# Will this change to a Trainium2 kernel pass its check?

The kernel runs 3 model parts in a row (tinystar, lstm, stablelm) on the 8 cores of one Trainium2 chip. It is written with Tile and Bass and kept as a source tree under src/, which a build step joins into one file. The check builds it, runs it in the instruction-level simulator with the race detector on, and compares the outputs with a reference. The source before the change passes.

## The change

~~~diff
--- a/src/duet.py
+++ b/src/duet.py
@@ -32,7 +32,7 @@
             s.done(s.pe, self.c.ident)
         return piece
     def by_step(self, n):
-        return lambda s: s.give(("inputs", n // 2), s.dve, cell.by_step(s, s.dve, self.ls, n // 2, n % 2))
+        return lambda s: s.give(("inputs", n // 2, n % 2), s.dve, cell.by_step(s, s.dve, self.ls, n // 2, n % 2))
     def own_inputs(self, i):
         def piece(s):
             s.sp.wait(s.dve, s.dve.n)
@@ -65,14 +65,14 @@
     def spread(self, g):
         return lambda s: self.decode.spread(s, g)
     def pieces(self):
-        low, high = (0, 1), (2, 3)
+        one = lambda n: self.drive(n // 2, range(4), (n % 2,))
         return (
-            (self.second_drive, self.by_step(2), self.by_step(3), self.own_inputs(0), self.turn(2), self.late(3), self.drive(1, low), self.turn(2)),
-            (self.drive(1, high), self.by_step(4), self.by_step(5), self.own_inputs(1), self.columns, self.late(3), self.drive(2, low)),
-            (self.product(0), self.drive(2, (2,)), self.first_rows, self.by_step(6), self.by_step(7), self.turn(2), self.late(3),
-             self.drive(2, (3,)), self.turned_rows(0), self.turn(3), self.warm(4)),
-            (self.drive(3, (0, 1, 2)), self.turn(1), self.statistics, self.late(3), self.own_inputs(2)),
-            (self.drive(3, (3,)), self.turn(3), self.late(3), self.own_inputs(3), self.own_columns, self.qkv(0), self.turn(1), self.warm(2)),
+            (self.second_drive, self.by_step(2), self.by_step(3), self.own_inputs(0), self.turn(2), self.late(3), one(2), self.turn(2)),
+            (one(3), self.by_step(4), self.turn(1), self.columns, self.late(3), self.own_inputs(1), one(4)),
+            (self.product(0), self.drive(2, (0, 1), (1,)), self.first_rows, self.by_step(5), self.turn(2), self.late(3), self.drive(2, (2, 3), (1,)),
+             self.turned_rows(0), self.turn(2), self.warm(4)),
+            (self.statistics, self.by_step(6), self.late(3), self.own_inputs(2), one(6)),
+            (self.by_step(7), self.turn(3), self.late(3), self.own_inputs(3), self.own_columns, self.qkv(0), one(7), self.turn(2)),
             (self.turn(4), self.late(4), self.qkv(1), self.turn(1), self.rotate, self.turn(1), self.warm(4)),
             (self.product(1), self.queries, self.decode.prepare, self.late(4), self.turn(4), self.scores(0), self.turned_rows(1), self.rows(0)),
             (self.late(4), self.product(2), self.exp, self.turn(4), self.scores(1), self.weigh(0), self.scores(2), self.rows(1), self.weigh(1),
@@ -83,7 +83,7 @@
         inputs = lambda n: lambda: start.send_inputs(ls, self.exchange, n)
         rows = lambda i: lambda: self.outputs.rows(self.exchange, ls, i)
         tokens = lambda: self.outputs.tokens(self.exchange, ls)
-        return ((inputs(4), inputs(5)), (inputs(6), inputs(7)), (lambda: gather(sl.x[:], ls.first[:]),), (), (rows(0),), (), (rows(1),),
+        return ((inputs(4),), (inputs(5), inputs(6)), (lambda: gather(sl.x[:], ls.first[:]), inputs(7)), (), (rows(0),), (), (rows(1),),
                 (rows(2), tokens))
     def run(self, outputs):
         self.outputs = outputs
@@ -98,16 +98,15 @@
             self.stream.pump(s, 2)
             self.keys.turn(s, 4)
         for n, (pieces, sends) in enumerate(zip(self.pieces(), self.sends())):
-            steps.run(lanes, arena, c, ls, n, self.exchange, pieces, sends)
+            steps.run(lanes, arena, c, ls, n, self.exchange, pieces, sends, n < 2)
             if n == 3:
                 norm.power(lanes, c, sl, self.exchange.cc.last_trigger)
                 with Section(lanes, "centre") as s:
                     heads.turned(s, arena, c, sl)
         self.mix()
+        outputs.rows(self.exchange, ls, 3)
         for half in range(2):
             self.exchange.gather(sl.mixall[half][:].rearrange("p r u b -> p r (u b)"), sl.mixt[half][:].rearrange("p u b -> p (u b)"))
-            if half == 0:
-                outputs.rows(self.exchange, ls, 3)
         outputs.store_tokens()
         for i in range(4):
             outputs.store_rows(i)
--- a/src/lstm/cell.py
+++ b/src/lstm/cell.py
@@ -16,12 +16,12 @@
     return n
 def drive(s, arena, c, p, i, quarters, steps=(0, 1)):
     nc = s.lanes.nc
-    s.claim(s.pe, ("inputs", i), ("gates", i % 2))
+    s.claim(s.pe, *(("inputs", i, t) for t in steps), ("gates", i % 2))
     for q in quarters:
         for t in steps:
             out = gate(arena, i, t, q)
             for k in range(FT):
-                nc.tensor.matmul(out, lhsT=p.w_in[:, k, q * P:(q + 1) * P], rhs=p.xs[i][:, t, k, :], start=i > 0 and q == IN and k == 0, stop=False,
+                nc.tensor.matmul(out, lhsT=p.w_in[:, k, q * P:(q + 1) * P], rhs=p.xs[i][:, t, k, :], start=i > 0 and t == 0 and q in (IN, OUT) and k == 0, stop=False,
                                  skip_group_check=True)
             last = nc.tensor.matmul(out, lhsT=p.b_in[:, q * P:(q + 1) * P], rhs=c.ones[:, 0:SEQS], start=False, stop=False, skip_group_check=True)
     s.pe.mark(last)
--- a/src/lstm/steps.py
+++ b/src/lstm/steps.py
@@ -1,6 +1,6 @@
 from src.common.order import Section
 from src.lstm import cell
-def run(lanes, arena, c, p, n, exchange, pieces, after):
+def run(lanes, arena, c, p, n, exchange, pieces, after, hold):
     i, t = divmod(n, 2)
     with Section(lanes, f"step{n}") as s:
         s.early(s.pe, arena.pairs[i % 2])
@@ -22,7 +22,7 @@
         s.sp.wait(s.pe, first)
         for piece in pieces:
             piece(s)
-    exchange.gather(p.state[i][:, t], p.send[t][:])
+    exchange.gather(p.state[i][:, t], p.send[t][:], hold=hold)
     for piece in after:
         piece()
 
~~~

## Review

The diff changes the start flag and the claim keys in drive of src/lstm/cell.py. This look asks how gate places the four quarters in PSUM, what by_step writes, and what the other functions of that file wait for.

~~~text
$ cat -n src/lstm/cell.py | sed -n '1,75p'
1	from src.common import moves
2	from src.common.types import P, Act, Alu
3	from src.lstm.config import CELL, FORGET, FT, IN, KT, OUT, SEQS
4	def gate(arena, i, t, q, n=1):
5	    bank = t if q < OUT else 1 - t
6	    return arena.bank(2 * (i % 2) + bank)[:, q * SEQS:(q + n) * SEQS]
7	def fold(s, p):
8	    both = p.w_in[:, 0:2, :]
9	    s.dve.mark(s.lanes.nc.vector.tensor_tensor(both, both, p.w_in[:, FT:KT, :], Alu.add))
10	    s.hand(s.dve, p.w_in)
11	def by_step(s, lane, p, i, t):
12	    src = p.xt[2 * i + t]
13	    view = src[:].rearrange("p r (f b) -> p f b r", f=FT)
14	    n = moves.copy(s, lane, p.xs[i][:, t].rearrange("p f (b r) -> p f b r", r=8), view)
15	    s.done(lane, p.xs[i], src)
16	    return n
17	def drive(s, arena, c, p, i, quarters, steps=(0, 1)):
18	    nc = s.lanes.nc
19	    s.claim(s.pe, ("inputs", i), ("gates", i % 2))
20	    for q in quarters:
21	        for t in steps:
22	            out = gate(arena, i, t, q)
23	            for k in range(FT):
24	                nc.tensor.matmul(out, lhsT=p.w_in[:, k, q * P:(q + 1) * P], rhs=p.xs[i][:, t, k, :], start=i > 0 and q == IN and k == 0, stop=False,
25	                                 skip_group_check=True)
26	            last = nc.tensor.matmul(out, lhsT=p.b_in[:, q * P:(q + 1) * P], rhs=c.ones[:, 0:SEQS], start=False, stop=False, skip_group_check=True)
27	    s.pe.mark(last)
28	    s.done(s.pe, p.w_in, p.b_in, p.xs[i], c.ones, arena.pairs[i % 2])
29	def back(s, arena, p, i, t, state):
30	    nc, counts = s.lanes.nc, []
31	    for q in range(4):
32	        for k in range(KT):
33	            last = nc.tensor.matmul(gate(arena, i, t, q), lhsT=p.w_back[:, k, q * P:(q + 1) * P], rhs=state[:, k, :],
34	                                    start=i + t == 0 and q in (IN, OUT) and k == 0, stop=k == KT - 1, skip_group_check=True)
35	            if (q, k) in ((IN, 0), (CELL, KT - 1), (OUT, KT - 1)):
36	                counts.append(s.pe.mark(last))
37	    s.done(s.pe, p.w_back, arena.pairs[i % 2])
38	    s.give(p.w_back.name, s.pe)
39	    return counts
40	def advance(s, arena, p, i, t, most, ready):
41	    nc = s.lanes.nc
42	    old, new = p.cell[t], p.cell[1 - t]
43	    flat = p.gate[:].rearrange("p q b -> p (q b)")
44	    s.act.wait(s.pe, most)
45	    sig = s.act.mark(nc.scalar.activation(flat[:, 0:CELL * SEQS], gate(arena, i, t, IN, 2), Act.Sigmoid))
46	    tan = s.act.mark(nc.scalar.activation(p.gate[:, CELL, :], gate(arena, i, t, CELL), Act.Tanh))
47	    s.dve.wait(s.act, sig)
48	    s.dve.mark(nc.vector.tensor_tensor(p.prod[:, 1, :], p.gate[:, FORGET, :], old[:], Alu.mult))
49	    s.dve.wait(s.act, tan)
50	    s.dve.mark(nc.vector.tensor_tensor(p.prod[:, 0, :], p.gate[:, IN, :], p.gate[:, CELL, :], Alu.mult))
51	    s.dve.wait_self()
52	    n = s.dve.mark(nc.vector.tensor_tensor(new[:], p.prod[:, 0, :], p.prod[:, 1, :], Alu.add))
53	    s.act.wait(s.pe, ready)
54	    out = s.act.mark(nc.scalar.activation(p.gate[:, OUT, :], gate(arena, i, t, OUT), Act.Sigmoid))
55	    s.give(("gates", i % 2), s.act, out)
56	    s.done(s.act, arena.pairs[i % 2])
57	    s.act.wait(s.dve, n)
58	    n = s.act.mark(nc.scalar.activation(p.prod[:, 0, :], new[:], Act.Tanh))
59	    s.dve.wait(s.act, n)
60	    s.hand(s.act, p.gate, p.prod, new)
61	    s.dve.mark(nc.vector.tensor_tensor(p.send[t][:], p.gate[:, OUT, :], p.prod[:, 0, :], Alu.mult))
62	    s.hand(s.dve, p.send[t])
63	    s.hand(s.dve, p.gate, p.prod, *p.cell, skip=1)
~~~

For i 2, gate puts t 0 quarters below OUT in bank 0 and its OUT in bank 1, t 1 the reverse. In the new step 2, drive(2, (0, 1), (1,)) stands before by_step(5), which fills xs[2][:, 1] by lines 12 to 14. After the change, drive claims ("inputs", i, t) at line 19. The claim comes from Section, imported in src/lstm/steps.py from src/common/order.py: what does it do with a key not yet given?

~~~text
$ cat -n src/common/order.py | sed -n '1,80p'
1	class Lane:
2	    def __init__(self, engine, sem):
3	        self.engine, self.sem, self.n, self.seen = engine, sem, 0, {}
4	    def mark(self, inst, by=1):
5	        inst.then_inc(self.sem, by)
6	        self.n += by
7	        return self.n
8	    def wait(self, other, n):
9	        if n > self.seen.get(other, 0):
10	            self.engine.wait_ge(other.sem, n)
11	            self.seen[other] = n
12	    def wait_self(self):
13	        self.wait(self, self.n)
14	class Lanes:
15	    def __init__(self, tc, dmas):
16	        nc = tc.nc
17	        self.tc, self.nc = tc, nc
18	        self.spare = [tc.alloc_semaphore(f"dma{i}") for i in range(dmas)]
19	        self.pe = Lane(nc.tensor, tc.alloc_semaphore("lane_pe"))
20	        self.act = Lane(nc.scalar, tc.alloc_semaphore("lane_act"))
21	        self.dve = Lane(nc.vector, tc.alloc_semaphore("lane_dve"))
22	        self.pool = Lane(nc.gpsimd, tc.alloc_semaphore("lane_pool"))
23	        self.sp = Lane(nc.sync, None)
24	        self.dmas = []
25	    def dma(self):
26	        lane = Lane(None, self.spare.pop(0))
27	        self.dmas.append(lane)
28	        return lane
29	class Section:
30	    def __init__(self, lanes, name):
31	        self.lanes, self.name, self.keys, self.credits, self.arrivals = lanes, name, {}, {}, {}
32	        self.ends, self.hands, self.banks = {}, [], {}
33	        self.pe, self.act, self.dve, self.pool, self.sp = lanes.pe, lanes.act, lanes.dve, lanes.pool, lanes.sp
34	    def _all(self):
35	        return [self.pe, self.act, self.dve, self.pool, self.sp, *self.lanes.dmas]
36	    def __enter__(self):
37	        for lane in self._all():
38	            lane.n, lane.seen = 0, {}
39	        self.guard = self.lanes.tc.tile_critical(name=self.name, done=self.keys)
40	        self.guard.__enter__()
41	        return self
42	    def done(self, lane, *tensors):
43	        self.banks.update({(lane, t.name): (lane.n, t) for t in tensors if t.name.startswith("banks")})
44	        self.ends.setdefault(lane, {}).update((t.name, t) for t in tensors if not t.name.startswith("banks"))
45	    def hand(self, lane, *tensors, skip=0):
46	        self.hands.append((lane, lane.n + skip, tensors))
47	    def early(self, lane, *tensors):
48	        lane.engine.clobber_nop([lane.engine.lower_ap(t[:]) for t in tensors])
49	    def give(self, what, lane, n=None):
50	        self.credits.setdefault(what, []).append((lane, lane.n if n is None else n))
51	    def claim(self, lane, *what):
52	        for one in what:
53	            for other, n in self.credits.pop(one, ()):
54	                lane.wait(other, n)
55	    def arrived(self, lane, tensor):
56	        for dma, n in self.arrivals.get(tensor.name, ()):
57	            lane.wait(dma, n)
58	    def load(self, lane, out, in_, *tensors, engine=None, run=None):
59	        cap = {"max_dma_last_dim": run} if run else {}
60	        n = lane.mark((engine or self.lanes.nc.sync).dma_start(out=out, in_=in_, **cap), 16)
61	        if tensors:
62	            self.done(lane, *tensors)
63	        return n
64	    def __exit__(self, *args):
65	        if args[0] is None:
66	            for (lane, _), (n, bank) in self.banks.items():
67	                self.keys.setdefault((lane.sem, n), []).append(bank[:])
68	            for lane, n, tensors in self.hands:
69	                self.keys.setdefault((lane.sem, min(n, lane.n)), []).extend(t[:] for t in tensors)
70	            for lane in self._all():
71	                if lane.n:
72	                    self.keys.setdefault((lane.sem, lane.n), []).extend(t[:] for t in self.ends.get(lane, {}).values())
73	        return self.guard.__exit__(*args)
~~~

claim pops with an empty default at lines 51 to 54, so a key not yet given emits no wait, and each Section starts with its own credits at line 31. Hazards now named: drive(2, (0, 1), (1,)) ahead of by_step(5); the start flag moved in cell.drive; the hold argument; the moved rows call. What do the methods of src/duet.py do around the first hunk?

~~~text
$ cat -n src/duet.py | sed -n '1,80p'
1	from src.common import norm
2	from src.common.order import Section
3	from src.common.types import Act
4	from src.common.warm import warm
5	from src.lstm import cell, project, start, steps
6	from src.lstm.config import EARLY
7	from src.stablelm import attend, heads, load, output
8	class Duet:
9	    def __init__(self, lanes, arena, c, ls, sl, keys, stream, exchange, ins, vectors):
10	        self.lanes, self.arena, self.c, self.ls, self.sl, self.stream, self.exchange = lanes, arena, c, ls, sl, stream, exchange
11	        self.keys, self.decode = keys, attend.Decode(lanes.nc, arena, c, sl)
12	        self.own, self.vectors, self.ins = lanes.dma(), vectors, ins
13	    def turn(self, n):
14	        return lambda s: self.keys.turn(s, n)
15	    def pump(self, n):
16	        return lambda s: self.stream.pump(s, n)
17	    def late(self, n):
18	        def piece(s):
19	            s.sp.wait(s.dve, s.dve.n)
20	            self.stream.pump(s, n)
21	        return piece
22	    def drive(self, i, quarters, step=(0, 1)):
23	        return lambda s: cell.drive(s, self.arena, self.c, self.ls, i, quarters, step)
24	    def second_drive(self, s):
25	        s.pe.wait(s.dve, s.dve.n)
26	        self.drive(0, range(4), (1,))(s)
27	    def columns(self, s):
28	        load.columns(s, self.arena, self.c, self.sl, 4)
29	    def warm(self, n):
30	        def piece(s):
31	            warm(s, self.arena, 5, self.c.ident[:], self.ls.w_back[:, 0, :], n)
32	            s.done(s.pe, self.c.ident)
33	        return piece
34	    def by_step(self, n):
35	        return lambda s: s.give(("inputs", n // 2), s.dve, cell.by_step(s, s.dve, self.ls, n // 2, n % 2))
36	    def own_inputs(self, i):
37	        def piece(s):
38	            s.sp.wait(s.dve, s.dve.n)
39	            project.own_columns(s, self.c, self.ls, i, self.own)
40	        return piece
41	    def product(self, i):
42	        return lambda s: project.product(s, self.arena, self.c, self.ls, i, 7)
43	    def turned_rows(self, i):
44	        return lambda s: project.turned(s, self.arena, self.c, self.ls, i, 7)
45	    def first_rows(self, s):
46	        project.first_rows(s, self.arena, self.c, self.ls, 6)
47	    def statistics(self, s):
48	        heads.statistics(s, self.sl)
49	    def own_columns(self, s):
50	        load.own_input(s, self.c, self.sl, self.own)
51	    def qkv(self, part):
52	        return lambda s: heads.project(s, self.arena, self.c, self.sl, part)
53	    def rotate(self, s):
54	        heads.rotate(s, self.sl)
55	    def queries(self, s):
56	        heads.spread(s, self.arena, self.c, self.sl, self.decode)
57	    def scores(self, g):
58	        return lambda s: self.decode.scores(s, g)
59	    def rows(self, *groups):
60	        return lambda s: self.decode.rows(s, *groups)
61	    def exp(self, s):
62	        self.c.table(s, Act.Exp)
63	    def weigh(self, g):
64	        return lambda s: self.decode.weigh(s, g)
65	    def spread(self, g):
66	        return lambda s: self.decode.spread(s, g)
67	    def pieces(self):
68	        low, high = (0, 1), (2, 3)
69	        return (
70	            (self.second_drive, self.by_step(2), self.by_step(3), self.own_inputs(0), self.turn(2), self.late(3), self.drive(1, low), self.turn(2)),
71	            (self.drive(1, high), self.by_step(4), self.by_step(5), self.own_inputs(1), self.columns, self.late(3), self.drive(2, low)),
72	            (self.product(0), self.drive(2, (2,)), self.first_rows, self.by_step(6), self.by_step(7), self.turn(2), self.late(3),
73	             self.drive(2, (3,)), self.turned_rows(0), self.turn(3), self.warm(4)),
74	            (self.drive(3, (0, 1, 2)), self.turn(1), self.statistics, self.late(3), self.own_inputs(2)),
75	            (self.drive(3, (3,)), self.turn(3), self.late(3), self.own_inputs(3), self.own_columns, self.qkv(0), self.turn(1), self.warm(2)),
76	            (self.turn(4), self.late(4), self.qkv(1), self.turn(1), self.rotate, self.turn(1), self.warm(4)),
77	            (self.product(1), self.queries, self.decode.prepare, self.late(4), self.turn(4), self.scores(0), self.turned_rows(1), self.rows(0)),
78	            (self.late(4), self.product(2), self.exp, self.turn(4), self.scores(1), self.weigh(0), self.scores(2), self.rows(1), self.weigh(1),
79	             self.turned_rows(2), self.scores(3), self.rows(2, 3), self.spread(0), self.spread(1)),
80	        )
~~~

The printed lines of src/common/order.py show that wait and claim emit their waits at the point where they are called. The diff touches src/lstm/steps.py at its run function. This look asks in what order run emits back, advance and the pieces, and which tensors the section declares at its start.

~~~text
$ cat -n src/lstm/steps.py | sed -n '1,40p'
1	from src.common.order import Section
2	from src.lstm import cell
3	def run(lanes, arena, c, p, n, exchange, pieces, after):
4	    i, t = divmod(n, 2)
5	    with Section(lanes, f"step{n}") as s:
6	        s.early(s.pe, arena.pairs[i % 2])
7	        if n == 0:
8	            state = p.h0t
9	            cell.back(s, arena, p, 0, 0, state)
10	            ready, _ = (cell.by_step(s, s.dve, p, 0, k) for k in range(2))
11	            s.pe.wait(s.dve, ready)
12	            cell.drive(s, arena, c, p, 0, (0, 1, 2), (0,))
13	            first = most = s.pe.n
14	            cell.drive(s, arena, c, p, 0, (3,), (0,))
15	            ready = s.pe.n
16	            s.done(s.pe, state)
17	        else:
18	            state = p.state[(n - 1) // 2]
19	            first, most, ready = cell.back(s, arena, p, i, t, state[:, (n - 1) % 2])
20	            s.hand(s.pe, state)
21	        cell.advance(s, arena, p, i, t, most, ready)
22	        s.sp.wait(s.pe, first)
23	        for piece in pieces:
24	            piece(s)
25	    exchange.gather(p.state[i][:, t], p.send[t][:])
26	    for piece in after:
27	        piece()
~~~

run emits back, advance, then the pieces in order at lines 19 to 24, and src/duet.py line 35 gives the key only when by_step runs, so in step 2 the new drive emits no wait for by_step(5). This follows p.xs from cell.drive. Where are xs, xt, w_in and cell allocated, and with what could xs[2] share memory?

~~~text
$ cat -n src/lstm/plan.py | sed -n '1,60p'
1	from src.common.types import BF16, F32, P
2	from src.lstm.config import FT, HID, KT, PER, SEQS, STEPS
3	class Plan:
4	    def __init__(self, arena):
5	        early = arena.region("act", skip=3072)
6	        self.xt = [early.take(f"ls_xt{n}", [P, 8, FT * PER], BF16) for n in range(STEPS)]
7	        act = arena.region("act", skip=12 * 1024)
8	        self.state = [act.take(f"ls_state{i}", [P, 2, KT, SEQS], BF16) for i in range(4)]
9	        self.h0t = act.take("ls_h0t", [P, KT, SEQS], BF16)
10	        self.xs = [act.take(f"ls_xs{i}", [P, 2, FT, SEQS], BF16) for i in range(4)]
11	        self.xown = act.take("ls_xown", [P, STEPS, SEQS], BF16)
12	        self.send = [act.take(f"ls_send{i}", [P, SEQS], BF16) for i in range(2)]
13	        self.cell = [act.take(f"ls_cell{i}", [P, SEQS], F32) for i in range(2)]
14	        self.gate = act.take("ls_gate", [P, 4, SEQS], F32)
15	        self.prod = act.take("ls_prod", [P, 2, SEQS], F32)
16	        self.xsend = act.take("ls_xsend", [P, STEPS, FT, PER], BF16)
17	        self.yt = act.take("ls_yt", [P, 2, SEQS], BF16)
18	        self.y1 = [act.take(f"ls_y1{i}", [SEQS, 2, P], BF16) for i in range(4)]
19	        self.y0 = arena.region("act", skip=46080).take("y0", [P, FT * P], BF16)
20	        const = arena.region("const", skip=11 * 1024)
21	        self.w_own = const.take("ls_w_own", [P, KT, P], BF16)
22	        self.b_in = const.take("ls_b_in", [1, 4 * P], BF16)
23	        self.b_own = const.take("ls_b_own", [P, 1], F32)
24	        raw = arena.region("raw")
25	        self.w_in = raw.take("ls_w_in", [P, KT, 4 * P], BF16)
26	        self.w_back = raw.take("ls_w_back", [P, KT, 4 * P], BF16)
27	        self.h0 = [arena.region("ring", skip=(8 + 9 * i) * 1024).take(f"ls_h0{i}", [SEQS, HID // 2], BF16) for i in range(2)]
28	        late = arena.region("ring", skip=62 * 1024)
29	        self.c0 = late.take("ls_c0", [SEQS, P], BF16)
30	        self.b_row = late.take("ls_b_row", [1, P], BF16)
31	        self.first = late.take("ls_first", [P, P], BF16)
~~~

The diff passes hold to exchange.gather and moves rows and send_inputs calls, and cell.drive reads p.xs. This look asks where hold is already a parameter, and which lines of src/ name xs, define gather, send_inputs, first_rows and product, or zero memory with memset.

~~~text
$ grep -rnE 'hold|\bxs\b|def gather|def send_inputs|def first_rows|def product|def own_columns|memset' src
src/duet.py:41:    def product(self, i):
src/duet.py:45:    def first_rows(self, s):
src/duet.py:49:    def own_columns(self, s):
src/duet.py:92:            start.send_inputs(ls, self.exchange, n, hold=n == 1)
src/tinystar/layers.py:13:            lanes.nc.gpsimd.memset(p.qt[E:E + 1, :, :], 0.0)
src/tinystar/start.py:12:    s.dve.mark(nc.vector.memset(p.qt[E:P, :, :], 0.0))
src/tinystar/start.py:13:    s.dve.mark(nc.vector.memset(p.kt[E:P, :, :], 1.0))
src/tinystar/start.py:14:    s.dve.mark(nc.vector.memset(p.vt[:, :, E:], 1.0))
src/common/consts.py:20:            n = s.pool.mark(nc.gpsimd.memset(ident32[:], 0.0))
src/common/consts.py:23:            s.dve.mark(nc.vector.memset(self.ones[:], 1.0))
src/common/consts.py:24:            n = s.dve.mark(nc.vector.memset(self.minus_half[:], -0.5))
src/common/exchange.py:16:    def gather(self, every, mine, pattern="R p f -> S p R f", hold=False):
src/common/exchange.py:20:        self.cc.wait_inc(sem, inc, acquire=[every], block_collective=hold)
src/lstm/start.py:17:def send_inputs(p, exchange, n, hold=False):
src/lstm/start.py:18:    exchange.gather(p.xt[n][:], p.xsend[:, n].rearrange("p f b -> p (f b)"), hold=hold)
src/lstm/project.py:5:def own_columns(s, c, p, i, lane):
src/lstm/project.py:6:    src = p.xs[i][:, :, bass.ds(c.pid % FT, 1), :].rearrange("p t f b -> p t (f b)")
src/lstm/project.py:7:    s.load(lane, p.xown[:, 2 * i:2 * i + 2, :], src, p.xown, p.xs[i])
src/lstm/project.py:8:def product(s, arena, c, p, i, bank):
src/lstm/project.py:29:def first_rows(s, arena, c, p, bank):
src/lstm/cell.py:14:    n = moves.copy(s, lane, p.xs[i][:, t].rearrange("p f (b r) -> p f b r", r=8), view)
src/lstm/cell.py:15:    s.done(lane, p.xs[i], src)
src/lstm/cell.py:24:                nc.tensor.matmul(out, lhsT=p.w_in[:, k, q * P:(q + 1) * P], rhs=p.xs[i][:, t, k, :], start=i > 0 and q == IN and k == 0, stop=False,
src/lstm/cell.py:28:    s.done(s.pe, p.w_in, p.b_in, p.xs[i], c.ones, arena.pairs[i % 2])
src/lstm/plan.py:10:        self.xs = [act.take(f"ls_xs{i}", [P, 2, FT, SEQS], BF16) for i in range(4)]
src/stablelm/attend.py:17:            s.dve.mark(self.nc.vector.memset(px[:], 0.0))
src/stablelm/load.py:22:    s.dve.mark(nc.vector.memset(p.quarter[:], 0.0))
src/stablelm/load.py:28:        s.dve.mark(nc.vector.memset(p.quarter[rows, g:g + 1], 1.0))
src/stablelm/heads.py:76:    cleared = s.dve.mark(s.lanes.nc.vector.memset(p.qx[:], 0.0))
~~~

xs is taken from region act after skip 12 KiB (plan.py lines 7 to 10); the grep shows src/lstm/cell.py line 14 as the one copy into it, and gather takes hold at exchange.py line 16. That grep also named src/tinystar, another of the three model parts. Which tinystar tiles lie in region act, and over the bytes of xs[2]?

~~~text
$ cat -n src/tinystar/plan.py | sed -n '1,45p'
1	from src.common.stream import Slots
2	from src.common.types import BF16, F32, P
3	from src.tinystar.config import B_Q, D, E, FFN, G_M, GROUPS, JT, KT, LAYERS, PARTS, VECTORS
4	class Plan:
5	    def __init__(self, arena):
6	        act = arena.region("act")
7	        self.x = [act.take(f"ts_x{h}", [P, part.stop - part.start], F32) for h, part in enumerate(PARTS)]
8	        self.kvall = [act.take("ts_kvall0", [P, 8, P], BF16)]
9	        self.wkv = [act.take("ts_wkv0", [P, KT, P], BF16)]
10	        act = arena.region("act", skip=12 * 1024)
11	        self.kvall.append(act.take("ts_kvall1", [P, 8, P], BF16))
12	        self.wkv.append(act.take("ts_wkv1", [P, KT, P], BF16))
13	        self.xn = act.take("ts_xn", [P, D], BF16)
14	        self.ht = act.take("ts_ht", [P, KT, P], BF16)
15	        self.qt = act.take("ts_qt", [P, GROUPS, 512], BF16)
16	        self.kt = act.take("ts_kt", [P, JT, P], BF16)
17	        self.kv = act.take("ts_kv", [P, P], BF16)
18	        self.vrow = act.take("ts_vrow", [P, JT, P], BF16)
19	        self.vt = act.take("ts_vt", [P, JT, E + 2], BF16)
20	        self.st = act.take("ts_st", [P, 2, 6], F32)
21	        self.mv = act.take("ts_mv", [P, 2], F32)
22	        self.rstd = act.take("ts_rstd", [P, 1], F32)
23	        self.top = act.take("ts_top", [P, 12], BF16)
24	        self.pt = [act.take(f"ts_pt{i}", [P, 512], BF16) for i in range(4)]
25	        self.inv = act.take("ts_inv", [P, 4], F32)
26	        self.quotient = act.take("ts_quotient", [P, 4, E], BF16)
27	        self.mix = act.take("ts_mix", [P, KT, P], BF16)
28	        self.hid = act.take("ts_hid", [P, FFN // P, P], BF16)
29	        self.tokens = arena.region("act", skip=37 * 1024).take("ts_tokens", [P, D], BF16)
30	        const = arena.region("const", skip=2048)
31	        self.mask = const.take("ts_mask", [P, 2 * P], BF16)
32	        late = arena.region("act", skip=43904)
33	        assert act.at <= late.at
34	        self.maskt = late.take("ts_maskt", [P, 2, P], BF16)
35	        self.rows = [const.take(f"ts_rows{l}", [1, 2 * D], BF16) for l in range(LAYERS)]
36	        self.vrows = [const.take(f"ts_vrows{l}", [VECTORS - B_Q, P], BF16) for l in range(LAYERS)]
37	        self.vec16 = [const.take(f"ts_vec16{l}", [P, G_M], BF16) for l in range(LAYERS)]
38	        self.other16 = [const.take(f"ts_other16{l}", [P, B_Q - G_M], BF16) for l in range(LAYERS)]
39	        self.vec = [const.take(f"ts_vec{l}", [P, VECTORS], F32) for l in range(LAYERS)]
40	        ring = arena.region("ring")
41	        self.slots = Slots([ring.take(f"ts_w{i}", [P, 6, D], BF16) for i in range(7)])
~~~

The bytes of xs[2] need the values of the sizes in src/lstm/plan.py and the rule by which region and take place tiles. This look asks for the constants FT, KT, PER, SEQS, STEPS, HID, IN and OUT in src/, and where region, take and bank are defined.

~~~text
$ grep -rnE '^[A-Z, 0-9]+ = |def (region|take|bank)\b|add_range|alloc_(sbuf|psum|tile)|overlap' src
src/main.py:2:EIGHT = ("core_a", "core_b", "hbm")
src/tinystar/config.py:1:LAYERS = 2
src/tinystar/config.py:2:TOKENS, D, HEADS, E, FFN = 1024, 768, 12, 64, 3072
src/tinystar/config.py:3:KT = D // 128
src/tinystar/config.py:4:EPS = 1e-5
src/tinystar/config.py:5:SCALE = 0.125
src/tinystar/config.py:6:NEG = -1e30
src/tinystar/config.py:7:JT = 8
src/tinystar/config.py:8:PARTS = (slice(0, 512), slice(512, D))
src/tinystar/config.py:9:GROUPS, PER = 3, 4
src/tinystar/config.py:10:ROWS = 32
src/tinystar/config.py:12:VECTORS = 61
src/tinystar/attend.py:6:FIRST = {3: 0, 2: 6, 1: 2, 0: 2}
src/tinystar/attend.py:7:LATER = {3: 0, 1: 2, 2: 0, 0: 2}
src/tinystar/attend.py:8:UNITS = ((6, 7), (4, 5), (3,), (2,), (1,), (0,))
src/schedule.py:18:SENDS = 2 + STEPS + STEPS + 1 + 1 + STEPS // 2 + 2 + 2
src/schedule.py:19:DMAS = RING + 4
src/common/arena.py:2:KB = 1024
src/common/arena.py:3:SIZES = {F32: 4, BF16: 2, U8: 1}
src/common/arena.py:4:REGIONS = {
src/common/arena.py:11:END = 160 * KB + 47616 + 128
src/common/arena.py:15:    def take(self, name, shape, dtype):
src/common/arena.py:27:        self.slab = nc.alloc_sbuf_tensor("arena", [P, END + 32], U8)
src/common/arena.py:28:        self.pairs = [nc.alloc_psum_tensor(f"banks{2 * i}{2 * i + 1}", [P, 1024], F32) for i in range(4)]
src/common/arena.py:30:        return self.nc.alloc_sbuf_tensor_at(name, list(shape), dtype, offset=self.base + at)
src/common/arena.py:31:    def region(self, name, skip=0):
src/common/arena.py:34:    def bank(self, i, n=1):
src/common/stream.py:1:RING = 10
src/common/stream.py:23:    def take(self):
src/common/exchange.py:4:NODE = 128
src/common/types.py:2:F32, BF16, U8 = mybir.dt.float32, mybir.dt.bfloat16, mybir.dt.uint8
src/common/types.py:4:CORES = 8
src/common/types.py:5:P = 128
src/common/types.py:6:GROUPS = [list(range(CORES))]
src/lstm/config.py:1:STEPS, SEQS, HID = 8, 96, 1024
src/lstm/config.py:2:KT = HID // 128
src/lstm/config.py:3:FT = 6
src/lstm/config.py:5:IN, FORGET, CELL, OUT = range(4)
src/lstm/config.py:6:EARLY = 4
src/build.py:13:SRC = Path(__file__).resolve().parent
(60 lines in all)
~~~

The grep gave the sizes but not PER; take is at arena.py line 15. With take packing closely, xs[2] starts at 12288 + 4 x 3072 + 1536 + 2 x 2304 = 30720, and t 1 at 31872, likely over ts_quotient and ts_mix. The diff of src/duet.py puts first_rows between drive and by_step(5). Does first_rows make DVE wait for PE past the drive?

~~~text
$ cat -n src/lstm/project.py | sed -n '1,60p'
1	import concourse.bass as bass
2	from src.common import moves
3	from src.common.types import P, Alu
4	from src.lstm.config import FT, KT, SEQS
5	def own_columns(s, c, p, i, lane):
6	    src = p.xs[i][:, :, bass.ds(c.pid % FT, 1), :].rearrange("p t f b -> p t (f b)")
7	    s.load(lane, p.xown[:, 2 * i:2 * i + 2, :], src, p.xown, p.xs[i])
8	def product(s, arena, c, p, i, bank):
9	    nc = s.lanes.nc
10	    ps = arena.bank(bank)[:, 0:2 * SEQS]
11	    s.claim(s.pe, bank)
12	    for k in range(KT):
13	        last = nc.tensor.matmul(ps, lhsT=p.w_own[:, k, :], rhs=p.state[i][:, :, k, :], start=k == 0, stop=k == KT - 1)
14	    s.dve.wait(s.pe, s.pe.mark(last))
15	    n = s.dve.mark(nc.vector.scalar_tensor_tensor(p.yt[:].rearrange("p t b -> p (t b)"), ps, p.b_own[:, 0:1],
16	                                                  p.xown[:, 2 * i:2 * i + 2, :].rearrange("p t b -> p (t b)"), Alu.add, Alu.add))
17	    s.give(bank, s.dve)
18	    s.give("yt", s.dve, n)
19	    s.done(s.pe, p.w_own, p.state[i], arena.pairs[bank // 2])
20	    s.done(s.dve, p.yt, p.b_own, p.xown, arena.pairs[bank // 2])
21	def turned(s, arena, c, p, i, bank):
22	    ps = arena.bank16(bank)[0:SEQS, 0:2 * P]
23	    s.claim(s.pe, bank, "yt")
24	    n = moves.turn(s, c, ps, [p.yt[:, t, :] for t in range(2)])
25	    s.give(bank, s.act, moves.copy_after(s, s.act, p.y1[i][:].rearrange("p t u -> p (t u)"), ps, (s.pe, n)))
26	    s.done(s.pe, p.yt, c.ident, arena.pairs[bank // 2])
27	    s.hand(s.act, p.y1[i])
28	    s.done(s.act, arena.pairs[bank // 2])
29	def first_rows(s, arena, c, p, bank):
30	    ps = arena.bank16(bank)[:, 0:P]
31	    s.claim(s.pe, bank, "yt")
32	    n = moves.turn(s, c, ps, [p.yt[:].rearrange("p t b -> p (t b)")[:, 0:P]])
33	    s.give(bank, s.dve, moves.copy_after(s, s.dve, p.first[:], ps, (s.pe, n)))
34	    s.done(s.pe, p.yt)
35	    s.hand(s.dve, p.first)
~~~

moves.turn marks n on PE after the drive, and copy_after gets (s.pe, n) at project.py lines 32 and 33, so DVE likely runs by_step(5) after those drive reads, leaving an ordered read of stale bytes. Does docs/ say how a read of unwritten or another tensor's bytes is detected?

~~~text
$ grep -rnE 'uninit|unwritten|never written|not written|stale|other tensor|another tensor|last written|owner|before any write|shadow|poison' docs
(library or docs, not printed)
~~~

The lines of project.py leave two things open: whether copy_after really waits, and whether moves.copy or moves.turn add waits of their own. src/lstm/project.py and src/lstm/cell.py import moves from src/common. Which waits do copy, turn and copy_after emit?

~~~text
$ cat -n src/common/moves.py | sed -n '1,50p'
1	from src.common.types import P
2	def turn(s, c, out, tiles, rows=slice(0, P)):
3	    n, at = rows.stop - rows.start, 0
4	    for t in tiles:
5	        cols = t.shape[-1]
6	        last = s.lanes.nc.tensor.transpose(out[0:cols, at:at + n], t, c.ident[rows, rows])
7	        at += n
8	    return s.pe.mark(last)
9	def copy(s, lane, out, in_):
10	    nc = s.lanes.nc
11	    return lane.mark((nc.scalar.copy if lane is s.act else nc.vector.tensor_copy)(out, in_))
12	def copy_after(s, lane, out, in_, *counts):
13	    for other, n in counts:
14	        lane.wait(other, n)
15	    return copy(s, lane, out, in_)
~~~

The placement is still likely only. The grep pointed to src/common/arena.py for take at line 15, region at 31 and bank at 34. How are offsets rounded, where does region act start, and which bytes do xs[2], ts_quotient and ts_mix cover?

~~~text
$ cat -n src/common/arena.py | sed -n '1,45p'
1	from src.common.types import BF16, F32, P, U8
2	KB = 1024
3	SIZES = {F32: 4, BF16: 2, U8: 1}
4	REGIONS = {
5	    "const": (0, 17 * KB),
6	    "act": (17 * KB, 47616),
7	    "ring": (17 * KB + 47616, 63 * KB),
8	    "raw": (80 * KB + 47616, 16 * KB),
9	    "keys": (96 * KB + 47616, 64 * KB + 128),
10	}
11	END = 160 * KB + 47616 + 128
12	class Region:
13	    def __init__(self, arena, name, start, size):
14	        self.arena, self.name, self.at, self.end = arena, name, start, start + size
15	    def take(self, name, shape, dtype):
16	        size = SIZES[dtype]
17	        for n in shape[1:]:
18	            size *= n
19	        at = self.at
20	        self.at += -(-size // 32) * 32
21	        assert self.at <= self.end, f"{name} ends {self.at - self.end} bytes behind region {self.name}"
22	        return self.arena.place(name, shape, dtype, at)
23	class Arena:
24	    def __init__(self, nc):
25	        self.nc = nc
26	        self.base = -(-nc.sbuf_base // 32) * 32
27	        self.slab = nc.alloc_sbuf_tensor("arena", [P, END + 32], U8)
28	        self.pairs = [nc.alloc_psum_tensor(f"banks{2 * i}{2 * i + 1}", [P, 1024], F32) for i in range(4)]
29	    def place(self, name, shape, dtype, at):
30	        return self.nc.alloc_sbuf_tensor_at(name, list(shape), dtype, offset=self.base + at)
31	    def region(self, name, skip=0):
32	        start, size = REGIONS[name]
33	        return Region(self, name, start + skip, size - skip)
34	    def bank(self, i, n=1):
35	        first = i % 2 * 512
36	        return self.pairs[i // 2][:, first:first + 512 * n]
37	    def bank16(self, i, n=1):
38	        return self.bank(i, n).bitcast(BF16)
~~~

copy_after waits on each count it is given (moves.py lines 12 to 15), and arena.py lines 15 to 22 round each tile to 32 bytes, so xs[2] overlaps ts_quotient and ts_mix. The docs grep pointed to 02-psum.md line 170, which tells of an error when a matmul with start=False would add onto PSUM bytes whose last writer was another tensor, counting only elements whose written bit is set; those lines did not show the SBUF rule, so that stays open. What does the check report?

## Verdict

1. The change moves by_step(5) from step 1 to step 2, behind drive(2, (0, 1), (1,)), which reads xs[2][:, 1]. Before, by_step(5) ran in step 1, ahead of each drive(2, ...).
2. The new claim names ("inputs", 2, 1), but order.py lines 51 to 54 emit no wait for a key not yet given. PE therefore reads before the copy of cell.py line 14.
3. Race: first_rows lies between. Its turn marks PE after the drive and copy_after makes DVE wait for it (project.py 32 and 33, moves.py 12 to 15). by_step(5) follows on DVE, so the late write is ordered behind the read.
4. Bytes: in act, xs[2] starts at 12288 + 4 x 3072 + 1536 + 2 x 2304 = 30720, and t 1 covers 31872 to 33024. With rounding to 32 bytes, ts_quotient covers 31712 to 32224 and ts_mix 32224 to 33760. The read meets bytes of other tensors.
5. Start flags: t 0 comes first in both pairs, and IN and OUT open both banks (cell.py 4 to 6); t 1 then writes the other columns without a start. one(4) and one(6) claim the gates given at line 55.
6. hold exists at exchange.py line 16; its effect on queues, and the moved rows call, stay open and weigh less.
7. The premature read weighs most. Whether the simulator stops at it or computes on stale data was not read; a bad read is likely, wrong values the alternative.

Forecast: bad read.

## The check

~~~text
tile_stack_tinystar_lstm_stablelm.py: 35 modules, 1617 lines
E   concourse.bass_interp.WorkerFailure: Worker process crashed during simulation: 1 (exit code 1), 2 (exit code 1), 3 (exit code 1), 5 (exit code 1), 6 (exit code 1), 8 (exit code 1)
E   Worker 1 raised RuntimeError: Attempt to read data for sbuf tensor timed_kernel/ls_xs2_154 (id: 67) accessed memory that's potentially conflicting with
E     - timed_kernel/ts_quotient_116 (debug: Some(OpDebugInfo(OpDebugInfoData { op_name: None, tensorizer_id: None, filename: Some("tile_stack_tinystar_lstm_stablelm.py"), lineno: Some(40), bass_funcname: Some("common_arena__Arena.place"), kernel_name: Some("test_tile_stack_tinystar_lstm_stablelm:timed_kernel"), 
E    [len(self.mem_ids) = 191]
E   caused by RuntimeError: in instruction I-2413: OpDebugInfo(OpDebugInfoData { op_name: None, tensorizer_id: None, filename: Some("tile_stack_tinystar_lstm_stablelm.py"), lineno: Some(317), bass_funcname: Some("lstm_cell__drive"), kernel_name: Some("test_tile_stack_tinystar_lstm_stablelm:timed_kernel"), 
E   (The other workers' errors are in this exception's `raised`, and on stderr.)
1 failed
~~~

## Finding the cause

The message answers it: drive read ls_xs2 where ts_quotient was the last writer, so the check reports the premature read. The change also adds hold to the gather of steps.py, moves outputs.rows and reorders the sends. src/common/exchange.py holds gather; how do its semaphores and hold work, and does the order of sends matter there?

~~~text
$ cat -n src/common/exchange.py | sed -n '1,50p'
1	from concourse import mybir
2	from concourse.replica_groups import get_cc_xor_peer_info
3	from src.common.types import CORES, GROUPS
4	NODE = 128
5	class Exchange:
6	    def __init__(self, tc, sems, buffers):
7	        self.tc, self.used = tc, 0
8	        self.open = tc.collective(replica_groups=GROUPS, shared_outs=buffers, sems=sems)
9	    def __enter__(self):
10	        self.cc = self.open.__enter__()
11	        return self
12	    def __exit__(self, *args):
13	        if args[0] is None:
14	            assert self.used == len(self.cc.sems), f"{self.used} sends"
15	        return self.open.__exit__(*args)
16	    def gather(self, every, mine, pattern="R p f -> S p R f", hold=False):
17	        sem = self.cc.sems[self.used]
18	        self.used += 1
19	        inc = self.cc.remote_dma_broadcast_einops(every, mine, remote_sem=sem, repeat=pattern)
20	        self.cc.wait_inc(sem, inc, acquire=[every], block_collective=hold)
21	    def to_first(self, every, mine, slot):
22	        sem = self.cc.sems[self.used]
23	        self.used += 1
24	        peers = [get_cc_xor_peer_info(r, r) for r in range(CORES)]
25	        for arm in self.tc.SwitchCoreId([mybir.EngineType.Pool], n=NODE):
26	            r = arm.logical % CORES
27	            peer = get_cc_xor_peer_info(arm.logical, r)
28	            self.cc.remote_dma(slot(r), mine, remote_sem=sem, pid=peer.peer_pid, routing_id=peer.peer_routing_id, dma_engine_mask=peer.peer_dma_mask)
29	            if r == 0:
30	                self.cc.wait_inc(sem, sum(p.peer_dma_mask.bit_count() for p in peers), acquire=[every])
~~~

The message has settled the premature read. The rest of the second and third hunk of the change in src/duet.py is not yet printed as it stands now. In what order do the changed pieces, sends and rows calls stand from line 67 on?

~~~text
$ cat -n src/duet.py | sed -n '64,125p'
64	        return lambda s: self.decode.weigh(s, g)
65	    def spread(self, g):
66	        return lambda s: self.decode.spread(s, g)
67	    def pieces(self):
68	        one = lambda n: self.drive(n // 2, range(4), (n % 2,))
69	        return (
70	            (self.second_drive, self.by_step(2), self.by_step(3), self.own_inputs(0), self.turn(2), self.late(3), one(2), self.turn(2)),
71	            (one(3), self.by_step(4), self.turn(1), self.columns, self.late(3), self.own_inputs(1), one(4)),
72	            (self.product(0), self.drive(2, (0, 1), (1,)), self.first_rows, self.by_step(5), self.turn(2), self.late(3), self.drive(2, (2, 3), (1,)),
73	             self.turned_rows(0), self.turn(2), self.warm(4)),
74	            (self.statistics, self.by_step(6), self.late(3), self.own_inputs(2), one(6)),
75	            (self.by_step(7), self.turn(3), self.late(3), self.own_inputs(3), self.own_columns, self.qkv(0), one(7), self.turn(2)),
76	            (self.turn(4), self.late(4), self.qkv(1), self.turn(1), self.rotate, self.turn(1), self.warm(4)),
77	            (self.product(1), self.queries, self.decode.prepare, self.late(4), self.turn(4), self.scores(0), self.turned_rows(1), self.rows(0)),
78	            (self.late(4), self.product(2), self.exp, self.turn(4), self.scores(1), self.weigh(0), self.scores(2), self.rows(1), self.weigh(1),
79	             self.turned_rows(2), self.scores(3), self.rows(2, 3), self.spread(0), self.spread(1)),
80	        )
81	    def sends(self):
82	        ls, sl, gather = self.ls, self.sl, self.exchange.gather
83	        inputs = lambda n: lambda: start.send_inputs(ls, self.exchange, n)
84	        rows = lambda i: lambda: self.outputs.rows(self.exchange, ls, i)
85	        tokens = lambda: self.outputs.tokens(self.exchange, ls)
86	        return ((inputs(4),), (inputs(5), inputs(6)), (lambda: gather(sl.x[:], ls.first[:]), inputs(7)), (), (rows(0),), (), (rows(1),),
87	                (rows(2), tokens))
88	    def run(self, outputs):
89	        self.outputs = outputs
90	        lanes, arena, c, ls, sl = self.lanes, self.arena, self.c, self.ls, self.sl
91	        for n in range(EARLY):
92	            start.send_inputs(ls, self.exchange, n, hold=n == 1)
93	        with Section(lanes, "start_state") as s:
94	            start.start_state(s, arena, c, ls)
95	            c.table(s, Act.Sigmoid)
96	            load.small(s, self.ins, sl, self.vectors)
97	            s.sp.wait(s.act, s.act.n)
98	            self.stream.pump(s, 2)
99	            self.keys.turn(s, 4)
100	        for n, (pieces, sends) in enumerate(zip(self.pieces(), self.sends())):
101	            steps.run(lanes, arena, c, ls, n, self.exchange, pieces, sends, n < 2)
102	            if n == 3:
103	                norm.power(lanes, c, sl, self.exchange.cc.last_trigger)
104	                with Section(lanes, "centre") as s:
105	                    heads.turned(s, arena, c, sl)
106	        self.mix()
107	        outputs.rows(self.exchange, ls, 3)
108	        for half in range(2):
109	            self.exchange.gather(sl.mixall[half][:].rearrange("p r u b -> p r (u b)"), sl.mixt[half][:].rearrange("p u b -> p (u b)"))
110	        outputs.store_tokens()
111	        for i in range(4):
112	            outputs.store_rows(i)
113	        for half in range(2):
114	            output.run(lanes, arena, sl, half)
115	            rows = slice(half * 64, half * 64 + 64)
116	            self.exchange.to_first(sl.y2all[half][rows], sl.y2[half][rows], lambda r: sl.y2all[half][rows, r, :])
117	        for half in range(2):
118	            outputs.store_last(sl.y2all[half], half)
119	    def mix(self):
120	        d = self.decode
121	        with Section(self.lanes, "mix") as s:
122	            self.stream.pump(s, len(self.stream.loads) - self.stream.sent)
123	            d.weigh(s, 2)
124	            d.weigh(s, 3)
125	            d.mix(s, 0)
~~~

The change also moves keys.turn between steps, with 4, 1, 4, 0 and 5 in steps 0 to 4 of the diff, against 4, 0, 5, 1 and 4 before. Where are turn, pump, rows and store_rows defined in src/, and which lines use bank numbers?

~~~text
$ grep -rnE 'def (turn|pump|rows|store_rows|tokens|store_tokens|turned_rows)\b|\.bank(16)?\(|wait_inc' src
src/duet.py:13:    def turn(self, n):
src/duet.py:15:    def pump(self, n):
src/duet.py:43:    def turned_rows(self, i):
src/duet.py:59:    def rows(self, *groups):
src/outputs.py:11:    def tokens(self, exchange, ls):
src/outputs.py:13:    def rows(self, exchange, ls, i):
src/outputs.py:15:    def store_tokens(self):
src/outputs.py:18:    def store_rows(self, i):
src/tinystar/start.py:22:    ps = arena.bank16(6)[:, 0:2 * P]
src/tinystar/project.py:10:        ps = arena.bank16(6 + h)
src/tinystar/project.py:24:    out = arena.bank(0)[:, 0:P]
src/tinystar/project.py:34:        out = arena.bank(2 + n)[:, 0:P]
src/tinystar/ffn.py:11:        out = arena.bank(2 + h)[:, 0:part.stop - part.start]
src/tinystar/ffn.py:35:                last = nc.tensor.matmul(arena.bank(bank)[:, i * P:(i + 1) * P], lhsT=w[:, k, :], rhs=p.ht[:, k, :], start=k == 0, stop=k == KT - 1)
src/tinystar/ffn.py:43:            n = s.act.mark(nc.scalar.activation(p.hid[:, t, :], arena.bank(bank)[:, i * P:(i + 1) * P], Act.Gelu_apprx_tanh,
src/tinystar/attend.py:29:        s, p, high, ps = self.s, self.p, slice(E, P), self.arena.bank16(5)
src/tinystar/attend.py:43:            out = self.arena.bank(bank + b // 4)
src/tinystar/attend.py:49:        ps = self.arena.bank(bank, 2 if m > 1 else 1)
src/tinystar/attend.py:57:        ps = self.arena.bank(3)[E:E + 1, :]
src/tinystar/attend.py:66:    def turn(self, g, unit):
src/tinystar/attend.py:72:        ps = self.arena.bank(bank)[:, 0:len(unit) * width].rearrange("p (j n) -> p j n", n=width)
src/tinystar/attend.py:84:        self.weighed[g, unit] = s.act.mark(self.nc.scalar.activation(p.pt[n % 4][:, 0:cols], self.arena.bank(bank)[:, 0:cols], Act.Exp))
src/tinystar/attend.py:95:                last = nc.tensor.matmul(self.arena.bank(bank)[:, m * P:m * P + E + 1], lhsT=p.pt[n % 4][:, at:at + P], rhs=p.vt[:, j, 0:E + 1],
src/tinystar/attend.py:100:        ps = self.arena.bank(6 + g % 2).rearrange("p (m n) -> p m n", n=P)
src/tinystar/attend.py:110:        ps = self.arena.bank16(3)[0:E, 0:4 * P]
src/tinystar/load.py:33:    ps = arena.bank16(bank)[:, 0:n]
src/common/norm.py:20:def turn(s, c, bank, ps, tiles, ready):
src/common/warm.py:4:        last = s.lanes.nc.tensor.matmul(arena.bank(bank), lhsT=lhs, rhs=rhs, start=True, stop=True)
src/common/moves.py:2:def turn(s, c, out, tiles, rows=slice(0, P)):
src/common/arena.py:38:        return self.bank(i, n).bitcast(BF16)
src/common/stream.py:33:    def pump(self, s, n=1):
src/common/exchange.py:20:        self.cc.wait_inc(sem, inc, acquire=[every], block_collective=hold)
src/common/exchange.py:30:                self.cc.wait_inc(sem, sum(p.peer_dma_mask.bit_count() for p in peers), acquire=[every])
src/lstm/start.py:9:        ps = arena.bank16(6 + h)[:, 0:n * P]
src/lstm/start.py:21:    ps = arena.bank16(4)
src/lstm/start.py:25:    ps = arena.bank16(5)
src/lstm/project.py:10:    ps = arena.bank(bank)[:, 0:2 * SEQS]
src/lstm/project.py:22:    ps = arena.bank16(bank)[0:SEQS, 0:2 * P]
src/lstm/project.py:30:    ps = arena.bank16(bank)[:, 0:P]
src/lstm/cell.py:6:    return arena.bank(2 * (i % 2) + bank)[:, q * SEQS:(q + n) * SEQS]
(57 lines in all)
~~~

gather takes the next semaphore by its count and only passes hold to block_collective (exchange.py lines 16 to 20), so the order of sends sets the semaphores; the code of keys.turn was not shown, and stays open. Line 72 of src/duet.py shows by_step(5) behind the drive. Does placing it before that drive let the check pass?

The message names ls_xs2, read in cell.drive, with ts_quotient as last writer of those bytes. The change moved by_step(5) to step 2, and line 72 of src/duet.py emits drive(2, (0, 1), (1,)) two pieces before it. At that point the credits hold no ("inputs", 2, 1), so claim (order.py lines 51 to 54) emits no wait, and PE multiplies xs[2][:, 1] at 31872 to 33024 of act, while ts_quotient and ts_mix at 31712 to 33760 still own the bytes. first_rows then makes DVE wait for PE, so by_step(5) writes afterwards. The new key per step is sound where by_step stands first; the order of pieces on line 72 set the fault off. by_step(5) needs to precede the drive, so that its credit exists and the claim becomes a wait.

~~~diff
--- a/src/duet.py
+++ b/src/duet.py
@@ -69,7 +69,7 @@
         return (
             (self.second_drive, self.by_step(2), self.by_step(3), self.own_inputs(0), self.turn(2), self.late(3), one(2), self.turn(2)),
             (one(3), self.by_step(4), self.turn(1), self.columns, self.late(3), self.own_inputs(1), one(4)),
-            (self.product(0), self.drive(2, (0, 1), (1,)), self.first_rows, self.by_step(5), self.turn(2), self.late(3), self.drive(2, (2, 3), (1,)),
+            (self.product(0), self.by_step(5), self.drive(2, (0, 1), (1,)), self.first_rows, self.turn(2), self.late(3), self.drive(2, (2, 3), (1,)),
              self.turned_rows(0), self.turn(2), self.warm(4)),
             (self.statistics, self.by_step(6), self.late(3), self.own_inputs(2), one(6)),
             (self.by_step(7), self.turn(3), self.late(3), self.own_inputs(3), self.own_columns, self.qkv(0), one(7), self.turn(2)),
~~~

The check likely passes: PE waits for the DVE count of by_step(5) before the first drive of step 2, and DVE reaches by_step(5) after product(0), whose PE mark stands ahead, so no cycle opens. The key turns and hold were not fully read and remain the risk.

~~~text
tile_stack_tinystar_lstm_stablelm.py: 35 modules, 1617 lines
Relative error of output 0 in the simulator: 4.513e-03
Relative error of output 1 in the simulator: 4.838e-03
Relative error of output 2 in the simulator: 5.945e-03
1 passed
~~~

## Why

In step 2 of src/duet.py the change placed drive(2, (0, 1), (1,)) before by_step(5), whose copy fills xs[2][:, 1]. claim in src/common/order.py pops an absent key with an empty default, so ("inputs", 2, 1), not yet given in that Section, put no wait on PE; first_rows, between the two, made DVE wait for PE. In the first run drive read ls_xs2 at bytes conflicting with ts_quotient. The second run, with only by_step(5) moved ahead of that drive, passed; it does not separate the new wait on PE from the earlier place on DVE. In the source before the change and in the version that passed, each drive stood behind the by_step that fills the xs it reads; the version with one drive ahead of its by_step failed.

Read before the verdict: src/lstm/cell.py:1-75, src/common/order.py:1-80, src/duet.py:1-80, src/lstm/steps.py:1-40, src/lstm/plan.py:1-60, src/tinystar/plan.py:1-45, src/lstm/project.py:1-60, src/common/moves.py:1-50, src/common/arena.py:1-45.
